# Will this change to a Trainium2 kernel pass its check?

The kernel runs 4 model parts in a row (eva02, gmlpl, whispd, pythia410) on the 8 cores of one Trainium2 chip. It is written with Tile and Bass and kept as a source tree under src/, which a build step joins into one file. The check builds it, runs it in the instruction-level simulator with the race detector on, and compares the outputs with a reference. The source before the change passes.

## The change

~~~diff
--- a/src/eva02/own.py
+++ b/src/eva02/own.py
@@ -33,24 +33,31 @@
     t = s.pool(env.nc.gpsimd.tensor_tensor(out=w.xo[:], in0=w.x1[:], in1=high(w.x1), op=Alu.subtract))
     s.keep(t, w.x1, w.xo)
 def seed_ffn(env, s, p, k, w, pair, whole):
-    eye = k.ident[:w.own, :w.own]
-    seeds = [(k.ones[:, :w.own], p.brow[1])] + [(eye, high(w.x1)), (eye, w.xo)] * whole
-    t = seed_rows(env, s, env.arena.pair(pair, 512, w.own), seeds)
+    eye = k.ident[:32, :32]
+    seeds = [(k.ones[:, :32], p.brow[1])] + [(eye, high(w.x1)), (eye, w.xo)] * whole
+    t = seed_rows(env, s, env.arena.pair(pair, 512, 32), seeds)
     s.keep(t, p.brow[1], k.ones, env.arena.pairs[pair])
     if whole:
         s.keep(t, w.x1, w.xo, k.ident)
 def sum_ffn(env, s, k, w, pair):
-    ps = env.arena.pair(pair, 512, w.own)
-    ticks = add_rows(env, s, k, ps, w.land, w.n, 16)
+    ps = env.arena.pair(pair, 512, 32)
+    ticks = add_rows(env, s, k, ps, w.land, 2, 16)
     s.keep(ticks[-1], w.land, k.picks[16][0])
     return ps, ticks
-def add_residual(env, s, w, ps, ticks, pair):
+def add_residual(env, s, w, pair, ticks, rows=slice(0, 32)):
     for h in range(2):
         cols = slice(h * 512, (h + 1) * 512)
         wait(env.nc.vector, ticks[h])
-        t = s.dve(env.nc.vector.tensor_tensor(out=w.out[:, cols], in0=ps[:, h, :], in1=w.x1[:, cols], op=Alu.add))
+        t = s.dve(env.nc.vector.tensor_tensor(out=w.out[rows, cols], in0=env.arena.pair(pair)[rows, h, :], in1=w.x1[rows, cols], op=Alu.add))
     s.keep(t, w.out, w.x1, env.arena.pairs[pair])
     return t
+def rest(env, s, p, k, w, pair):
+    rows = slice(32, 48)
+    ps = env.arena.pair(pair)[rows]
+    seed_rows(env, s, ps, [(k.ones[:, :16], p.brow[1])])
+    ticks = add_rows(env, s, k, ps, w.land[:, 2:3, :], 1, 16)
+    s.keep(ticks[-1], w.land, k.picks[16][0], p.brow[1], k.ones)
+    add_residual(env, s, w, pair, ticks, rows)
 def copy_out(env, s, w, ps, ready, pair):
     for h in range(2):
         wait(env.nc.scalar, ready[h])
--- a/src/eva02/pieces.py
+++ b/src/eva02/pieces.py
@@ -7,9 +7,12 @@
     def down(self, fill):
         for j in range(c.FFK):
             fill.add(lambda s, bank, j=j: self.turn_hidden(s, bank, j))
-        for i in range(self.w.n):
+        for i in range(self.w.n - 1):
             for h in range(2):
                 fill.add(lambda s, bank, i=i, h=h: self.down_half(s, bank, i, h), needs=i + h == 0)
+    def rest(self, fill):
+        for h in range(2):
+            fill.add(lambda s, bank, h=h: self.down_half(s, bank, self.w.n - 1, h))
     def turn_hidden(self, s, bank, j):
         nc, p, w = self.nc, self.p, self.w
         ps = self.env.arena.bank16(bank, w.n * 128, c.FFW)
--- a/src/eva02/steps.py
+++ b/src/eva02/steps.py
@@ -146,8 +146,11 @@
         else:
             own.seed_ffn(env, s, p, k, w, pair, False)
             ps, ticks = own.sum_ffn(env, s, k, w, pair)
-            done = own.add_residual(env, s, w, ps, ticks, pair)
+            done = own.add_residual(env, s, w, pair, ticks)
             norm.stats(s, w.out[:].rearrange("p (h n) -> p h n", h=2), [done, None], w.out)
+def finish_rest(env, k, p, pair):
+    with Section(env, "eva_out_rest") as s:
+        own.rest(env, s, p, k, p.w["b"], pair)
 def store(env, w):
     for i in w.slots:
         t = c.ORDER[i]
--- a/src/gmlpl/steps.py
+++ b/src/gmlpl/steps.py
@@ -43,7 +43,8 @@
         done = between(s)
         warm(env, s, k, 3)
         wait(env.nc.tensor, done)
-        env.fill.put(s, 4, (7, 3, 2))
+        env.fill.put(s, 3, (7, 3, 2))
+        warm(env, s, k, 1)
         normed = spatial.norm_gate(env, s, p, w, mv)
         mixed = spatial.mix(env, s, p, k, w, (4, 5, 6), normed, ps_done)
         s.keep(mixed, pairs[2], pairs[3], w.u)
--- a/src/schedule.py
+++ b/src/schedule.py
@@ -44,7 +44,6 @@
     eva.project(env, k, e, pipe)
     Source(env, w, k, env.fill)
     eload.third(env, e, stream)
-    wload.ffn_weights(env, w, stream)
     with meet(env, "a", ea.land[:]) as m:
         eva.attend(env, pipe, 4, turn_over=True)
         m.scatter(ea.part[:], a=16)
@@ -73,6 +72,7 @@
         m.scatter(ea.part[:], a=16)
     eva.gate_and_seeds(env, k, e, 1)
     gload.wout(env, g, stream, after=eb.ht)
+    wload.ffn_weights(env, w, stream)
     with meet(env, "a", ga.rows[:], env.y0[0:2]) as m:
         eva.finish(env, k, e, "a", 1, OwnNorm(env, ga))
         m.gather(ga.xn[:], SPREAD, a=16)
@@ -93,8 +93,9 @@
     wload.output_weights(env, w, stream, "o", after=ga.st_all)
     gmlp.project_main(env, k, g, "a")
     eva.collect_hidden(env, k, e, "b")
-    EvaPieces(env, e, k, eb).down(env.fill)
-    with meet(env, "a", w.land[:, 0, :], ga.land[:], w.xb[:], env.y1[0:2], eb.land[:], w.mg[:]) as m:
+    down = EvaPieces(env, e, k, eb)
+    down.down(env.fill)
+    with meet(env, "a", w.land[:, 0, :], ga.land[:], w.xb[:], env.y1[0:2], eb.land[:, 0:2, :], w.mg[:]) as m:
         gmlp.mix(env, k, g, lambda s: normalize(env, s, eb, None))
         m.scatter(g.part3[:], whisp.TO_OWNERS, a=wc.OWN)
         gmlp.partials(env, k, g)
@@ -106,7 +107,7 @@
         m.gather(ga.out[:], TO_DRAM, a=16)
         pload.keys(env, q, stream, pcache.CHUNKS[:3], after=w.xb)
         whisp.self_norm(env, k, w)
-        m.scatter(eb.part[:], a=16)
+        m.scatter(eb.part[:, 0:2, :], a=16)
         whisp.self_attend(env, k, w)
         m.gather(w.mix[:], STATS)
     enter = Enter(env, g, k, gb)
@@ -131,9 +132,11 @@
     eva.columns(env, k, q.cols)
     pythia.turn_keys(env, k, q, pcache.CHUNKS[:3])
     pcache.clear(env, q)
-    with meet(env, "a", w.land[:, 0, :], w.y[:]) as m:
+    down.rest(env.fill)
+    with meet(env, "a", w.land[:, 0, :], eb.land[:, 2:3, :], w.y[:]) as m:
         whisp.feed_forward(env, k, w)
         m.scatter(w.pd[:], whisp.TO_OWNERS, a=wc.OWN)
+        m.scatter(eb.part[:, 2:3, :], a=16)
         whisp.seed_finish(env, k, w)
         gmlp.norm_gate(env, k, g, "b")
         pythia.turn_keys(env, k, q, pcache.CHUNKS[3:], (4, 5), (0, 1, 2))
@@ -141,6 +144,7 @@
         m.gather(w.y2own[:], whisp.TO_ALL)
     pload.values(env, q, stream, 0, after=w.y)
     pload.values(env, q, stream, 1)
+    eva.finish_rest(env, k, e, 1)
     pcache.tables(env, q)
     GmlpPieces(env, g, k, gb).output(env.fill)
     eva.pieces(env, 3)
--- a/src/whispd/enter.py
+++ b/src/whispd/enter.py
@@ -10,7 +10,6 @@
     nc = env.nc
     ps = env.arena.pair(pair, 384, c.OWN)
     seed_rows(env, s, ps, [(k.ones[:, :c.OWN], bias), (k.ident[:c.OWN, :c.OWN], p.x0)])
-    env.fill.put(s, 1)
     ticks = add_rows(env, s, k, ps, p.land, 1, c.OWN)
     s.keep(ticks[-1], p.land, p.x0, bias, k.picks[c.OWN][0], k.ident, k.ones)
     wait(nc.vector, ticks[0])
--- a/src/whispd/steps.py
+++ b/src/whispd/steps.py
@@ -75,7 +75,7 @@
         s.keep(s.now("pe"), p.xn)
         prime(env, s, k, Act.Gelu_apprx_tanh)
         hid = ffn.up(env, s, p, (0, 1, 2), ready)
-        warm(env, s, k, 1)
+        env.fill.put(s, 2, (7, 6))
         ffn.down_partial(env, s, p, 2, hid, ready)
         s.keep(hid, env.arena.pairs[0], env.arena.pairs[1])
 def seed_finish(env, k, p):
~~~

## Review

The change splits the eva b feed-forward reduction into two scatters and moves fill pieces between steps. Which steps follow in the meet at line 97, where eb.land and env.y1[0:2] are received together, and which steps touch eb or the fill after it?

~~~text
$ cat -n src/schedule.py | sed -n '104,183p'
104	        eva.pieces(env, 2, (7, 5))
105	        gmlp.finish(env, k, g, "a", ea.out, 1)
106	        m.gather(ga.out[:], TO_DRAM, a=16)
107	        pload.keys(env, q, stream, pcache.CHUNKS[:3], after=w.xb)
108	        whisp.self_norm(env, k, w)
109	        m.scatter(eb.part[:], a=16)
110	        whisp.self_attend(env, k, w)
111	        m.gather(w.mix[:], STATS)
112	    enter = Enter(env, g, k, gb)
113	    with meet(env, "a", gb.rows[:], w.pays[:]) as m:
114	        norm = OwnNorm(env, gb)
115	        eva.finish(env, k, e, "b", 2, norm)
116	        whisp.cross_enter(env, k, w, lambda s: norm.apply(s, eb.out, None))
117	        m.gather(gb.xn[:], SPREAD, a=16)
118	        whisp.cross_attend(env, k, w)
119	        m.scatter(w.pay[:], "R (S a) n -> S a R n", a=wc.OWN)
120	    wload.output_weights(env, w, stream, "co", after=w.mixt)
121	    pload.keys(env, q, stream, pcache.CHUNKS[3:])
122	    with meet(env, "a", w.xn[:], gb.st_all[:]) as m:
123	        whisp.join(env, k, w, enter)
124	        pload.attention_weights(env, q, stream, after=w.fm)
125	        pload.down(env, q, stream, 1)
126	        m.gather(w.xn2[:], whisp.TO_ALL)
127	        m.gather(gb.st_rows[:], STATS)
128	    pload.up(env, q, stream, after=w.xn)
129	    pload.bias_rows(env, q, stream)
130	    gmlp.store(env, ga)
131	    eva.columns(env, k, q.cols)
132	    pythia.turn_keys(env, k, q, pcache.CHUNKS[:3])
133	    pcache.clear(env, q)
134	    with meet(env, "a", w.land[:, 0, :], w.y[:]) as m:
135	        whisp.feed_forward(env, k, w)
136	        m.scatter(w.pd[:], whisp.TO_OWNERS, a=wc.OWN)
137	        whisp.seed_finish(env, k, w)
138	        gmlp.norm_gate(env, k, g, "b")
139	        pythia.turn_keys(env, k, q, pcache.CHUNKS[3:], (4, 5), (0, 1, 2))
140	        whisp.finish(env, k, w)
141	        m.gather(w.y2own[:], whisp.TO_ALL)
142	    pload.values(env, q, stream, 0, after=w.y)
143	    pload.values(env, q, stream, 1)
144	    pcache.tables(env, q)
145	    GmlpPieces(env, g, k, gb).output(env.fill)
146	    eva.pieces(env, 3)
147	    with meet(env, "a", gb.land[:], env.y0[2:5], q.land[:, 0, :], env.y1[2:4], q.y[:]) as m:
148	        pythia.tokens(env, k, q, w.y)
149	        eva.pieces(env, len(env.fill.left))
150	        m.scatter(gb.part[:], a=16)
151	        m.gather(eb.out[:], TO_DRAM, a=16)
152	        pythia.attend(env, k, q)
153	        m.scatter(q.part[:], whisp.TO_OWNERS, a=pc.OWN)
154	        whisp.store(env, w)
155	        eva.store(env, eb)
156	        gmlp.finish(env, k, g, "b", eb.out, 2)
157	        m.gather(gb.out[:], TO_DRAM, a=16)
158	        pythia.finish(env, k, q)
159	        m.gather(q.yown[:], whisp.TO_ALL)
160	    gmlp.store(env, gb)
161	    pythia.store(env, q)
162	def run(tc, ins, outs):
163	    env = Env(tc, ins, outs, ZONES)
164	    nc = env.nc
165	    env.y0 = nc.dram_tensor("y0_all", [ec.SLOTS, 128, ec.D], dt.bfloat16)
166	    env.y1 = nc.dram_tensor("y1_all", [gc.TILES, 128, gc.D], dt.bfloat16)
167	    with tc.manual_schedule(engines=ORDERED):
168	        k = Constants(env, env.arena["const"])
169	        stream, env.fill = Stream(env), Fill(env)
170	        e, g = EvaPlan(env, k), GmlpPlan(env, k)
171	        env.block_diagonal = env.arena["wave_a"].end - 9216
172	        w = WhispPlan(env, k)
173	        q = PythiaPlan(env, k)
174	        program(env, k, stream, e, g, w, q)
~~~

The change cuts the last slot out of EvaPieces.down into rest. How does src/eva02/pieces.py write eb.part and release what it reads?

~~~text
$ cat -n src/eva02/pieces.py | sed -n '1,60p'
1	from concourse.mybir import ActivationFunctionType as Act
2	from src.common.section import wait
3	from src.eva02 import config as c
4	class Pieces:
5	    def __init__(self, env, p, k, w):
6	        self.env, self.nc, self.p, self.k, self.w = env, env.nc, p, k, w
7	    def down(self, fill):
8	        for j in range(c.FFK):
9	            fill.add(lambda s, bank, j=j: self.turn_hidden(s, bank, j))
10	        for i in range(self.w.n):
11	            for h in range(2):
12	                fill.add(lambda s, bank, i=i, h=h: self.down_half(s, bank, i, h), needs=i + h == 0)
13	    def turn_hidden(self, s, bank, j):
14	        nc, p, w = self.nc, self.p, self.w
15	        ps = self.env.arena.bank16(bank, w.n * 128, c.FFW)
16	        for i in range(w.n):
17	            tr = nc.tensor.transpose(ps[:, i * 128:(i + 1) * 128], w.hid[:, i, j * c.FFW:(j + 1) * c.FFW], self.k.ident[:])
18	        t = s.pe(tr)
19	        yield
20	        wait(nc.scalar, t)
21	        u = s.act(nc.scalar.activation(out=w.hidt[:, j, :], in_=ps, func=Act.Identity, scale=p.cols2("g_hid", j), bias=p.cols2("b_hid", j)))
22	        s.keep(t, w.hid, self.k.ident)
23	        s.keep(u, w.hidt, p.cols2.cols)
24	        return u
25	    def down_half(self, s, bank, i, h):
26	        nc, p, w, cols = self.nc, self.p, self.w, slice(h * 512, (h + 1) * 512)
27	        ps = self.env.arena.bank(bank)
28	        for j in range(c.FFK):
29	            mm = nc.tensor.matmul(ps, lhsT=w.hidt[:, j, i * 128:(i + 1) * 128], rhs=p.wdown[:, j, cols], start=j == 0, stop=j == c.FFK - 1)
30	        t = s.pe(mm)
31	        yield
32	        wait(nc.scalar, t)
33	        u = s.act(nc.scalar.copy(w.part[:, i, cols], ps))
34	        s.keep(t, w.hidt, p.wdown)
35	        s.keep(u, w.part)
36	        return u
~~~

The hazards are bytes of wdown reused early and a partial w.out read by norm.stats. Where does the eva plan put these tiles?

~~~text
$ cat -n src/eva02/plan.py | sed -n '1,80p'
1	from src.common.arena import F32
2	from src.common.columns import Columns
3	from src.common.norm import NormBuffers, STATS
4	from src.eva02 import config as c
5	class Plan:
6	    def __init__(self, env, k):
7	        a, s = env.arena, env.src
8	        t = a["front"].take
9	        self.x = [t(f"e_x{i}", [128, c.D]) for i in range(c.SLOTS)]
10	        self.xn = [t(f"e_xn{i}", [128, c.D]) for i in range(c.SLOTS)]
11	        self.ht = t("e_ht", [128, c.KT, c.TOKENS])
12	        self.wk, self.wq, self.wv = (t(f"e_w{n}", [128, c.KT, c.COLS]) for n in "kqv")
13	        self.cs = t("e_cs", [128, 2, c.SLOTS, 32])
14	        self.csx = t("e_csx", [128, 2, c.SLOTS, 128])
15	        self.ga16 = t("e_ga16", [128, 2, c.KT])
16	        self.ga = t("e_ga", [128, 2, c.KT], F32)
17	        self.raw = t("e_rawk", [128, c.TOKENS])
18	        self.ln1 = [NormBuffers(a["front"], f"e_ln1_{i}", 128, c.D, k.power) for i in range(c.SLOTS)]
19	        self.turnsin = [t("e_turnsin0", [128, c.TOKENS])]
20	        a["front"].rewind()
21	        self.wgu = t("e_wgu", [128, c.KT, 2, c.FF])
22	        self.wdown = t("e_wdown", [c.FFW, c.FFK, c.D])
23	        t = a["main"].take
24	        self.brow = [None, t("e_brow1", [1, c.D])]
25	        self.bgu = t("e_bgu", [1, 2, c.FF])
26	        self.silu = [t(f"e_silu{i}", [128, c.FF]) for i in range(2)]
27	        vec = [(n, s("eva02_" + n), 128) for n in ("g_m", "b_m")] + [(n, s("eva02_" + n), c.FFW) for n in ("g_hid", "b_hid")]
28	        self.cols2 = Columns(env, a["main"], "e2", 6, vec)
29	        env.main_free = a["main"].at
30	        self.brow[0] = t("e_brow0", [1, c.D])
31	        self.cos = t("e_cos", [128, c.TOKENS])
32	        self.sin = t("e_sin", [128, c.TOKENS])
33	        self.rot = t("e_rot", [128, 128])
34	        self.turnsin.append(t("e_turnsin1", [128, 384]))
35	        self.bq8 = t("e_bq8", [128, 1], F32)
36	        self.kk = t("e_kk", [128, c.TOKENS])
37	        self.v = t("e_v", [128, c.SLOTS, c.COLS])
38	        self.neg = [t(f"e_neg{i}", [128, 1], F32) for i in range(2)]
39	        self.sum = [t(f"e_sum{i}", [128, 1], F32) for i in range(2)]
40	        self.p = [t(f"e_p{i}", [128, c.TOKENS]) for i in range(2)]
41	        self.pt = [t(f"e_pt{i}", [128, c.TOKENS]) for i in range(2)]
42	        self.wo = t("e_wo", [128, c.D])
43	        self.w = {w: Wave(env, a["wave_" + w], k, w) for w in c.WAVES}
44	        self.cols = Columns(env, a["main"], "e", 6, [(n, s("eva02_" + n), 128) for n in ("b_q", "b_k", "b_v")])
45	class Wave:
46	    def __init__(self, env, zone, k, w):
47	        t, n, own = zone.take, len(c.WAVES[w]), c.own_rows(w)
48	        self.name, self.slots, self.own, self.n = w, c.WAVES[w], own, n
49	        self.land = t(f"e_land_{w}", [128, n, c.D])
50	        self.rows = t(f"e_rows_{w}", [128, n, c.D])
51	        self.ht = t(f"e_ht2_{w}", [128, c.KT, n * 128])
52	        self.part = t(f"e_part_{w}", [128, n, c.D])
53	        self.raw = t(f"e_raw_{w}", [128, n * 128])
54	        self.q = t(f"e_q_{w}", [128, n * 128])
55	        self.mixt = t(f"e_mixt_{w}", [128, n * 128])
56	        self.xo = t(f"e_xo_{w}", [own, c.D])
57	        self.x1 = t(f"e_x1_{w}", [own, c.D], F32)
58	        self.xn = t(f"e_xn2_{w}", [own, c.D])
59	        self.ln = NormBuffers(zone, f"e_ln2_{w}", own, c.D, k.power)
60	        self.hid = t(f"e_hid_{w}", [128, n, c.FF])
61	        self.hst = t(f"e_hst_{w}", [128, n, STATS], F32)
62	        self.st_rows = t(f"e_str_{w}", [n * STATS, 128], F32)
63	        self.st_all = t(f"e_sta_{w}", [n * STATS, 8, 128], F32)
64	        self.mv = t(f"e_mv_{w}", [128, n, 2], F32)
65	        self.hidt = t(f"e_hidt_{w}", [c.FFW, c.FFK, n * 128])
66	        self.out = env.arena["link"].take(f"e_out_{w}", [own, c.D])
~~~

The fill receives new pieces and changed put counts. Where in src/ are Fill and every user of it, and where are OwnNorm and Stream?

~~~text
$ grep -rnE 'fill\b|class Fill|class (Meet|Stream|OwnNorm|Enter)\b|def (meet|normalize)\b' src
src/gmlpl/steps.py:46:        env.fill.put(s, 4, (7, 3, 2))
src/gmlpl/enter.py:3:class OwnNorm:
src/gmlpl/pieces.py:6:class Enter:
src/gmlpl/pieces.py:10:            env.fill.add(lambda s, bank, kt=kt: self.turn(s, bank, kt))
src/gmlpl/pieces.py:12:            env.fill.add(lambda s, bank, i=i: self.gate(s, bank, i), needs=i == 0)
src/gmlpl/pieces.py:14:            env.fill.add(lambda s, bank, m=m: self.main(s, bank, m))
src/gmlpl/pieces.py:66:    def output(self, fill):
src/gmlpl/pieces.py:68:            fill.add(lambda s, bank, m=m: self.mix(s, bank, m))
src/gmlpl/pieces.py:71:                fill.add(lambda s, bank, i=i, h=h: self.partial(s, bank, i, h), needs=i + h == 0)
src/gmlpl/spatial.py:17:        t = s.pool(nc.gpsimd.affine_select(out=diag, in_=diag, pattern=[[1, 128]], compare_op=Alu.is_ge, fill=0.0, base=0, channel_multiplier=-1))
src/schedule.py:45:    Source(env, w, k, env.fill)
src/schedule.py:96:    EvaPieces(env, e, k, eb).down(env.fill)
src/schedule.py:145:    GmlpPieces(env, g, k, gb).output(env.fill)
src/schedule.py:149:        eva.pieces(env, len(env.fill.left))
src/schedule.py:169:        stream, env.fill = Stream(env), Fill(env)
src/common/warm.py:17:class Fill:
src/common/section.py:38:            self.env.fill.settle(self)
src/common/stream.py:2:class Stream:
src/common/constants.py:14:        nc.gpsimd.affine_select(out=self.ident32[:], in_=self.ident32[:], pattern=[[-1, 128]], compare_op=Alu.is_equal, fill=0.0, base=0, channel_multiplier=1)
src/common/exchange.py:18:def meet(env, stream, *dsts):
src/whispd/source.py:5:    def __init__(self, env, p, k, fill):
src/whispd/source.py:8:            fill.add(lambda s, bank, kt=kt: self.turn(s, bank, kt))
src/whispd/source.py:11:                fill.add(lambda s, bank, g=g, h=h: self.keys(s, bank, g, h), needs=g + h == 0)
src/whispd/source.py:13:            fill.add(lambda s, bank, i=i: self.values(s, bank, i))
src/whispd/steps.py:19:        env.fill.put(s, len(env.fill.left), (7, 5))
src/whispd/steps.py:54:        env.fill.put(s, 2, (7, 6))
src/whispd/steps.py:60:            env.fill.put(s, 2, (7, 6))
src/whispd/steps.py:66:        env.fill.put(s, len(env.fill.left), (6, 7))
src/whispd/enter.py:13:    env.fill.put(s, 1)
src/whispd/load.py:25:    nc.gpsimd.affine_select(out=p.mask[:], in_=p.mask[:], pattern=[[-1, c.T]], compare_op=Alu.is_ge, fill=c.MASK, base=0, channel_multiplier=1)
src/whispd/cross_attention.py:18:    env.fill.put(s, 1, hold=True)
src/whispd/cross_attention.py:25:    env.fill.settle(s)
src/pythia410/steps.py:12:        env.fill.put(s, 2) or warm(env, s, k, 8)
src/pythia410/steps.py:15:        env.fill.put(s, 1) or warm(env, s, k, 2)
src/pythia410/attention.py:14:    env.fill.put(s, 1) or warm(env, s, k, 3)
src/eva02/steps.py:57:            env.fill.put(s, n, banks)
src/eva02/steps.py:100:        env.fill.put(s, 1)
src/eva02/steps.py:106:        env.fill.put(s, len(env.fill.left))
src/eva02/steps.py:124:            env.fill.put(s, 2)
src/eva02/steps.py:142:            env.fill.put(s, 1)
(52 lines in all)
~~~

OwnNorm lies in src/gmlpl/enter.py. How many rows of eb.out do stats and apply read?

~~~text
$ cat -n src/gmlpl/enter.py | sed -n '1,60p'
1	from src.common.norm import row_apply, row_stats
2	from src.gmlpl import config as c
3	class OwnNorm:
4	    def __init__(self, env, w):
5	        self.env, self.w = env, w
6	    def stats(self, s, sums, ticks, home):
7	        sums = [(sums[:c.OWN, 0, :], ticks[0]), (sums[:c.OWN, 1, :c.D - 512], ticks[1])]
8	        self.section, self.ready = s, row_stats(self.env, s, self.w.ln, sums, c.EPS)
9	        s.keep(self.w.ln.read, home)
10	        return self.w.ln.read
11	    def apply(self, s, x, ready):
12	        ready = [self.ready, ready] if s is self.section else None
13	        done = row_apply(self.env, s, self.w.ln, self.w.xn[:], x[:c.OWN, :c.D], ready)
14	        s.keep(done, self.w.xn, x)
~~~

The change moves the pieces into feed_forward. What do self_norm, feed_forward and the other steps in src/whispd/steps.py do, and in what order do they take fill pieces?

~~~text
$ cat -n src/whispd/steps.py | sed -n '1,80p'
1	from concourse.mybir import ActivationFunctionType as Act
2	from src.common.norm import row_norm
3	from src.common.own import add_rows, seed_rows
4	from src.common.section import Section, wait
5	from src.common.warm import prime, warm
6	from src.whispd import config as c
7	from src.whispd import cross_attention, enter, ffn, self_attention
8	from src.whispd.block import back, heads_t, low_part, norm_sum, seed, turn
9	TO_OWNERS = "R (S a) n -> S (R a) n"
10	TO_ALL = "R a n -> S (R a) n"
11	def enter_rows(env, k, p, bias, pair, idle=0):
12	    with Section(env, "whisp_enter") as s:
13	        warm(env, s, k, idle)
14	        enter.own_rows(env, s, p, k, bias, pair)
15	def self_norm(env, k, p):
16	    with Section(env, "whisp_norm") as s:
17	        t = row_norm(env, s, [p.ln[0]], [(p.xb[:], p.xn[:], None)], c.EPS)
18	        s.keep(t, p.xb, p.xn)
19	        env.fill.put(s, len(env.fill.left), (7, 5))
20	def self_attend(env, k, p):
21	    with Section(env, "whisp_self") as s:
22	        ready = turn(env, s, p, k, p.xn, p.ht, (4, 6), "g_a", "b_a", None)
23	        warm(env, s, k, 3)
24	        s.keep(ready, p.xn)
25	        prime(env, s, k, Act.Exp)
26	        got = self_attention.project(env, s, p, k, ready)
27	        self_attention.attend(env, s, p, k, *got)
28	def cross_enter(env, k, p, beside):
29	    with Section(env, "whisp_cross_in") as s:
30	        ps = env.arena.pair(0, 384, c.T)
31	        seed(env, k, ps, c.T, p.brow[0], [(k.ident[:c.T, :c.T], p.xb)])
32	        s.keep(self_attention.turn_mix(env, s, p, k, 5), p.mixt)
33	        s.keep(s.now("pe"), p.brow[0], p.xb, k.ones, env.arena.pairs[0])
34	        beside(s)
35	def cross_attend(env, k, p):
36	    a = env.arena
37	    with Section(env, "whisp_cross") as s:
38	        ps = a.pair(0, 384, c.T)
39	        ticks = back(env, s, ps, p.mixt, p.wo, None)
40	        s.keep(ticks[-1], p.mixt, p.wo)
41	        t = norm_sum(env, s, p.ln[1], ps, ticks, p.hi, p.xn)
42	        warm(env, s, k, 6)
43	        ready = turn(env, s, p, k, p.xn, p.ht, (4, 6), "g_c", "b_c", t)
44	        low = low_part(env, s, ps, p.hi, p.lo)
45	        s.keep(ready, p.xn)
46	        prime(env, s, k, Act.Exp)
47	        qs = heads_t(env, s, p, p.q, p.wcq, p.ht, (2, 3), "b_cq", 0.125, ready=ready)
48	        s.keep(s.now("pe"), p.wcq, p.ht)
49	        cross_attention.attend(env, s, p, k, [qs, low, ready])
50	def join(env, k, p, other):
51	    a = env.arena
52	    with Section(env, "whisp_join") as s:
53	        prime(env, s, k, Act.Exp)
54	        env.fill.put(s, 2, (7, 6))
55	        ps = a.pair(0, 384, c.OWN)
56	        mine = k.own[c.OWN][:]
57	        seed(env, k, ps, c.OWN, p.brow[1], [(mine, p.hi), (mine, p.lo)])
58	        def beside():
59	            prime(env, s, k, Act.Gelu_apprx_tanh)
60	            env.fill.put(s, 2, (7, 6))
61	        t = cross_attention.join(env, s, p, beside)
62	        u = cross_attention.turn_mix(env, s, p, k, 4, t)
63	        ticks = back(env, s, ps, p.cmixt, p.wco, u)
64	        s.keep(ticks[-1], p.cmixt, p.wco, p.brow[1], p.hi, p.lo, k.own[c.OWN], k.ones)
65	        t = norm_sum(env, s, p.ln[2], ps, ticks, p.oh, p.xn2)
66	        env.fill.put(s, len(env.fill.left), (6, 7))
67	        low = low_part(env, s, ps, p.oh, p.ol)
68	        other.out(s, 5, other.stats(s))
69	        s.keep(t, p.xn2)
70	        s.keep(low, a.pairs[0])
71	def feed_forward(env, k, p, idle=0):
72	    with Section(env, "whisp_ffn") as s:
73	        warm(env, s, k, idle)
74	        ready = turn(env, s, p, k, p.xn, p.ht, (4, 6), "g_m", "b_m", None)
75	        s.keep(s.now("pe"), p.xn)
76	        prime(env, s, k, Act.Gelu_apprx_tanh)
77	        hid = ffn.up(env, s, p, (0, 1, 2), ready)
78	        warm(env, s, k, 1)
79	        ffn.down_partial(env, s, p, 2, hid, ready)
80	        s.keep(hid, env.arena.pairs[0], env.arena.pairs[1])
~~~

Pythia tiles are loaded while the late pieces of eva b now run. Where does src/pythia410/plan.py place its tiles, and do any lie on wave_b, on front wdown or on main brow1?

~~~text
$ cat -n src/pythia410/plan.py | sed -n '1,80p'
1	from src.common.arena import F32
2	from src.common.columns import Columns
3	from src.common.norm import NormBuffers
4	from src.pythia410 import config as c
5	class Plan:
6	    def __init__(self, env, k):
7	        a, s = env.arena, env.src
8	        zone = a["wave_a"]
9	        zone.rewind()
10	        self.kt = zone.take("p_kt", [128, c.B, c.KEYS])
11	        self.kc = [zone.take(f"p_kc{i}", [128, c.CHUNK, c.COLS]) for i in range(c.B // c.CHUNK)]
12	        assert zone.at <= env.block_diagonal
13	        zone.rewind(env.block_diagonal)
14	        self.qd = zone.take("p_qd", [128, c.B, 2 * c.B])
15	        a["front"].rewind()
16	        self.vc = [a["front"].take(f"p_vc{i}", [128, n, c.COLS]) for i, n in enumerate(c.SPLIT)]
17	        self.wdown = [None, a["front"].take("p_wdown1", [128, c.FK, c.D // 2])]
18	        assert a["front"].at <= env.gmlp_weights
19	        a["front"].rewind(env.gmlp_positions[0])
20	        self.wdown[0] = a["front"].take("p_wdown0", [128, c.FK, c.D // 2])
21	        assert a["front"].at <= env.gmlp_positions[1]
22	        zone = a["side"]
23	        zone.rewind()
24	        t = zone.take
25	        self.wqkv = t("p_wqkv", [128, c.KT, 3, c.COLS])
26	        self.wo = t("p_wo", [128, c.D])
27	        self.bqkv = t("p_bqkv", [1, 3, c.COLS])
28	        self.cs = t("p_cs", [c.B, 2, c.ROT])
29	        self.tab = t("p_tab", [c.B, 2, 4, c.ROT])
30	        self.ha = t("p_ha", [128, c.KT, c.B])
31	        self.hm = t("p_hm", [128, c.KT, c.B])
32	        vec = [(n, s("pythia410_" + n), 128) for n in ("g_a", "b_a", "g_m", "b_m", "b_up")]
33	        self.cols = Columns(env, zone, "p", 6, vec)
34	        assert zone.at <= env.whisp_kept
35	        zone.rewind(env.whisp_source[0])
36	        self.brow = [t(f"p_brow{i}", [1, c.D]) for i in range(2)]
37	        assert zone.at <= env.whisp_source[1]
38	        zone.rewind(env.whisp_outputs)
39	        self.wup = t("p_wup", [128, c.KT, c.FF])
40	        self.hid = t("p_hid", [128, c.FK, c.B])
41	        zone = a["main"]
42	        zone.rewind(env.main_free)
43	        t = zone.take
44	        self.part = t("p_part", [c.B, c.D])
45	        self.land = t("p_land", [c.B, 1, c.D])
46	        assert zone.at <= env.whisp_y[0]
47	        zone.rewind(env.whisp_y[1])
48	        self.x = t("p_x", [c.B, c.D])
49	        self.xn = t("p_xn", [c.B, c.D])
50	        self.ln = NormBuffers(zone, "p_ln", c.B, c.D, k.power)
51	        self.rt = t("p_rt", [c.B, 4, 4, c.ROT], F32)
52	        self.qkv = t("p_qkv", [c.B, 3, c.COLS])
53	        self.vt = t("p_vt", [128, c.B])
54	        self.neg = t("p_neg", [2 * c.B, 1], F32)
55	        self.sum = t("p_sum", [2 * c.B, 1], F32)
56	        self.p = t("p_p", [2 * c.B, c.KEYS])
57	        self.pt = t("p_pt", [128, 2 * c.B])
58	        self.pn = t("p_pn", [1, 2 * c.B])
59	        self.new = t("p_new", [128, c.B], F32)
60	        self.mixt = t("p_mixt", [128, c.B])
61	        self.yown = t("p_yown", [c.OWN, c.D])
62	        self.y = t("p_y", [c.B, c.D])
~~~

The pythia plan lays vc and p_wdown1 over front's e_wgu and e_wdown. Which sizes does src/eva02/config.py give?

~~~text
$ cat -n src/eva02/config.py | sed -n '1,40p'
1	ORDER = (1, 2, 3, 4, 0)
2	SLOTS = len(ORDER)
3	TOKENS = 128 * SLOTS
4	D = 1024
5	KT = D // 128
6	HEADS = 2
7	HD = 64
8	COLS = HEADS * HD
9	FF = 336
10	FFK, FFW = 3, 112
11	EPS = 1e-6
12	WAVES = {"a": (0, 1), "b": (2, 3, 4)}
13	ALL8 = ("core_a", "core_b", "hbm")
14	SHARDS = {
15	    "eva02_w_q": (None, ALL8), "eva02_w_k": (None, ALL8), "eva02_w_v": (None, ALL8),
16	    "eva02_b_q": (ALL8,), "eva02_b_k": (ALL8,), "eva02_b_v": (ALL8,),
17	    "eva02_w_o": (ALL8, None),
18	    "eva02_w_gate": (None, ALL8), "eva02_w_up": (None, ALL8), "eva02_b_gate": (ALL8,), "eva02_b_up": (ALL8,),
19	    "eva02_g_hid": (ALL8,), "eva02_b_hid": (ALL8,), "eva02_w_down": (ALL8, None),
20	}
21	def own_rows(wave):
22	    return 16 * len(WAVES[wave])
~~~

The offsets of p_vc and p_wdown1 in front need the pythia sizes. Which values do SPLIT, COLS, FK, D, B and OWN have in src/pythia410/config.py?

~~~text
$ cat -n src/pythia410/config.py | sed -n '1,40p'
1	ALL8 = ("core_a", "core_b", "hbm")
2	D = 1024
3	KT = D // 128
4	B = 48
5	OWN = 6
6	HD = 64
7	COLS = 128
8	PAST = 128
9	KEYS = PAST + 1
10	FF = 512
11	FK = FF // 128
12	ROT = 8
13	EPS = 1e-5
14	CHUNK = 8
15	SPLIT = (40, 8)
16	SHARDS = {
17	    "pythia410_w_q": (None, ALL8), "pythia410_w_k": (None, ALL8), "pythia410_w_v": (None, ALL8),
18	    "pythia410_b_q": (ALL8,), "pythia410_b_k": (ALL8,), "pythia410_b_v": (ALL8,),
19	    "pythia410_k_past": (None, ALL8, None, None), "pythia410_v_past": (None, ALL8, None, None),
20	    "pythia410_w_o": (ALL8, None), "pythia410_w_up": (None, ALL8), "pythia410_b_up": (ALL8,), "pythia410_w_down": (ALL8, None),
21	}
~~~

The rows that OwnNorm reads need the gmlp sizes. Which value does OWN have in src/gmlpl/config.py?

~~~text
$ cat -n src/gmlpl/config.py | sed -n '1,40p'
1	ALL8 = ("core_a", "core_b", "hbm")
2	D = 768
3	KT = D // 128
4	CH = 384
5	CK = CH // 128
6	INNER = 3072
7	TILES = 4
8	TOKENS = 128 * TILES
9	EPS = 1e-5
10	WAVES = {"a": (0, 1), "b": (2, 3)}
11	OWN = 32
12	SHARDS = {"gmlpl_g_s0": (ALL8,), "gmlpl_b_s0": (ALL8,), "gmlpl_w_out0": (ALL8, None)}
~~~

FFK 3, D 1024, FF 336 put e_wdown at 10752 to 16896 of front; SPLIT (40, 8), COLS 128, FK 4 and D 1024 put p_wdown1 at 12288 to 16384, inside it. Which tile does pload.down with 1 write, with what wait, and what else in the pythia loads writes front?

~~~text
$ grep -rnE 'def |stream\.load|after=|wdown|vc\b' src/pythia410/load.py
2:def rows(tile, past, first, n):
4:def keys(env, p, stream, chunks, after=None):
5:    stream.load(*[rows(p.kc[i], env.src("pythia410_k_past"), i * c.CHUNK, c.CHUNK) for i in chunks], after=after)
6:def values(env, p, stream, part, after=None):
7:    stream.load(rows(p.vc[part], env.src("pythia410_v_past"), part * c.SPLIT[0], c.SPLIT[part]), after=after)
8:def by_k(env, n):
10:def attention_weights(env, p, stream, after=None):
14:    stream.load(small, [(p.wqkv, p.wqkv[:, :, i, :], by_k(env, n)) for i, n in enumerate(("q", "k", "v"))], [(p.wo, p.wo[:], s("pythia410_w_o"))], after=after)
15:def up(env, p, stream, after=None):
16:    stream.load([(p.wup, p.wup[:], by_k(env, "up"))], after=after)
17:def down(env, p, stream, h, after=None):
18:    stream.load([(p.wdown[h], p.wdown[h][:], by_k(env, "down")[:, :, h * 512:(h + 1) * 512])], after=after)
19:def bias_rows(env, p, stream):
20:    stream.load([(p.brow[i], p.brow[i][:], env.src("pythia410_b_" + n).unsqueeze(0)) for i, n in enumerate(("o", "down"))])
~~~

The loads all pass through Stream, which the grep placed at src/common/stream.py line 2. Does load wait on a prior reader of other tiles at the same bytes, and what does after do?

~~~text
$ cat -n src/common/stream.py | sed -n '1,40p'
1	RING = 12
2	class Stream:
3	    def __init__(self, env, ring=RING):
4	        self.env = env
5	        self.sems = [env.tc.alloc_semaphore(f"load_{i}") for i in range(ring)]
6	        self.next = 0
7	        self.queues = {"sp": env.nc.sync, "act": env.nc.scalar}
8	    def load(self, *groups, queue="sp", after=None):
9	        issue = self.queues[queue]
10	        done = {}
11	        with self.env.tc.tile_critical(name="load", done=done):
12	            if after is not None:
13	                issue.keepalive_nop([issue.lower_ap(after[:])])
14	            for group in groups:
15	                sem = self.sems[self.next % len(self.sems)]
16	                self.next += 1
17	                count = 0
18	                for _, out, src in group:
19	                    issue.dma_start(out=out, in_=src).then_inc(sem, 16)
20	                    count += 16
21	                done[(sem, count)] = list({id(t): t[:] for t, _, _ in group}.values())
22	                if after is not None:
23	                    done[(sem, count)].append(after[:])
24	                    after = None
~~~

Load writes all of p_wdown1 with no after. e_wdown would be overwritten before rest. How does the check on the changed kernel report it?

## Verdict

1. The change moves the third slot's down_half of eva b from the fill emptied by self_norm to the fill in feed_forward, schedule.py line 135. pieces.py line 29 reads p.wdown there.
2. eva plan lines 20 to 22 put e_wgu at 0 and e_wdown behind 8*2*336*2 = 10752 bytes of front; e_wdown takes 3*1024*2 = 6144, so 10752 to 16896.
3. pythia plan lines 15 to 17 restart front: p_vc takes (40+8)*128*2 = 12288; p_wdown1 takes 4*512*2 = 4096, so 12288 to 16384, inside e_wdown.
4. schedule.py line 125 loads p_wdown1. Before, every down_half stood ahead of it. Now two stand behind it, and neither load nor stream.py restores e_wdown. They multiply with pythia's weights: a read of another tensor's bytes. This weighs most.
5. Norm of partial eb.out is closed: gmlpl/enter.py lines 7 and 13 read 32 rows.
6. Open: the moved ffn_weights and the matmul at partition 32 were not followed. The simulator's wording for step 4 is not shown; bad read is likely, wrong values second.

Forecast: bad read.

## The check

~~~text
tile_stack_eva02_gmlpl_whispd_pythia410.py: 50 modules, 2734 lines
E   concourse.bass_interp.WorkerFailure: Worker process crashed during simulation: 1 (exit code 1), 2 (exit code 1), 3 (exit code 1), 4 (exit code 1), 5 (exit code 1), 6 (exit code 1), 7 (exit code 1), 8 (exit code 1)
E   Worker 1 raised RuntimeError: Attempt to read data for sbuf tensor timed_kernel/e_wdown_147 (id: 49) accessed memory that's potentially conflicting with
E     - timed_kernel/p_wdown1_327 (debug: Some(OpDebugInfo(OpDebugInfoData { op_name: None, tensorizer_id: None, filename: Some("tile_stack_eva02_gmlpl_whispd_pythia410.py"), lineno: Some(103), bass_funcname: Some("common_arena__Zone.take"), kernel_name: Some("test_tile_stack_eva02_gmlpl_whispd_pythia410:timed_kernel"), 
E    [len(self.mem_ids) = 259]
E   caused by RuntimeError: in instruction I-2917: OpDebugInfo(OpDebugInfoData { op_name: None, tensorizer_id: None, filename: Some("tile_stack_eva02_gmlpl_whispd_pythia410.py"), lineno: Some(699), bass_funcname: Some("eva02_pieces__Pieces.down_half"), kernel_name: Some("test_tile_stack_eva02_gmlpl_whispd_pythia410:timed_kernel"), 
E   (The other workers' errors are in this exception's `raised`, and on stderr.)
1 failed
~~~

## Finding the cause

The run answered: down_half's read of e_wdown met bytes last written through p_wdown1. The cure is to hold that load back behind the two late reads. Which lines in src/pythia410 read wdown?

~~~text
$ grep -rnE 'wdown|def (finish|attend|tokens|tables)\b' src/pythia410
src/pythia410/output.py:27:        nc.tensor.matmul(ps[:, h, :], lhsT=p.hid[:, m, :], rhs=p.wdown[h][:, m, :], start=m == 0, stop=False)
src/pythia410/output.py:37:    s.keep(ticks[1], p.hid, *p.wdown, p.mixt, p.wo)
src/pythia410/output.py:39:def finish(env, s, p, k, pair):
src/pythia410/plan.py:17:        self.wdown = [None, a["front"].take("p_wdown1", [128, c.FK, c.D // 2])]
src/pythia410/plan.py:20:        self.wdown[0] = a["front"].take("p_wdown0", [128, c.FK, c.D // 2])
src/pythia410/steps.py:8:def tokens(env, k, p, y, idle=0):
src/pythia410/steps.py:22:def attend(env, k, p):
src/pythia410/steps.py:27:def finish(env, k, p, idle=0):
src/pythia410/cache.py:27:def tables(env, p):
src/pythia410/load.py:18:    stream.load([(p.wdown[h], p.wdown[h][:], by_k(env, "down")[:, :, h * 512:(h + 1) * 512])], after=after)
~~~

Does check.log name any other tensor than e_wdown and p_wdown1 in a conflict?

~~~text
$ grep -rnE 'conflicting with|uninitialized|Race|- timed_kernel|Worker [0-9] raised' check.log
33:RuntimeError: Attempt to read data for sbuf tensor timed_kernel/e_wdown_147 (id: 49) accessed memory that's potentially conflicting with
53:RuntimeError: Attempt to read data for sbuf tensor timed_kernel/e_wdown_147 (id: 49) accessed memory that's potentially conflicting with
73:RuntimeError: Attempt to read data for sbuf tensor timed_kernel/e_wdown_147 (id: 49) accessed memory that's potentially conflicting with
93:RuntimeError: Attempt to read data for sbuf tensor timed_kernel/e_wdown_147 (id: 49) accessed memory that's potentially conflicting with
113:RuntimeError: Attempt to read data for sbuf tensor timed_kernel/e_wdown_147 (id: 49) accessed memory that's potentially conflicting with
133:RuntimeError: Attempt to read data for sbuf tensor timed_kernel/e_wdown_147 (id: 49) accessed memory that's potentially conflicting with
153:RuntimeError: Attempt to read data for sbuf tensor timed_kernel/e_wdown_147 (id: 49) accessed memory that's potentially conflicting with
173:RuntimeError: Attempt to read data for sbuf tensor timed_kernel/e_wdown_147 (id: 49) accessed memory that's potentially conflicting with
190:E   Worker 1 raised RuntimeError: Attempt to read data for sbuf tensor timed_kernel/e_wdown_147 (id: 49) accessed memory that's potentially conflicting with
191:E     - timed_kernel/p_wdown1_327 (debug: Some(OpDebugInfo(OpDebugInfoData { op_name: None, tensorizer_id: None, filename: Some("tile_stack_eva02_gmlpl_whispd_pythia410.py"), lineno: Some(103), bass_funcname: Some("common_arena__Zone.take"), kernel_name: Some("test_tile_stack_eva0
~~~

Which lines carry the load of p_wdown1, the late rest and the pload.values calls in the changed src/schedule.py?

~~~text
$ cat -n src/schedule.py | sed -n '110,168p'
110	        m.scatter(eb.part[:, 0:2, :], a=16)
111	        whisp.self_attend(env, k, w)
112	        m.gather(w.mix[:], STATS)
113	    enter = Enter(env, g, k, gb)
114	    with meet(env, "a", gb.rows[:], w.pays[:]) as m:
115	        norm = OwnNorm(env, gb)
116	        eva.finish(env, k, e, "b", 2, norm)
117	        whisp.cross_enter(env, k, w, lambda s: norm.apply(s, eb.out, None))
118	        m.gather(gb.xn[:], SPREAD, a=16)
119	        whisp.cross_attend(env, k, w)
120	        m.scatter(w.pay[:], "R (S a) n -> S a R n", a=wc.OWN)
121	    wload.output_weights(env, w, stream, "co", after=w.mixt)
122	    pload.keys(env, q, stream, pcache.CHUNKS[3:])
123	    with meet(env, "a", w.xn[:], gb.st_all[:]) as m:
124	        whisp.join(env, k, w, enter)
125	        pload.attention_weights(env, q, stream, after=w.fm)
126	        pload.down(env, q, stream, 1)
127	        m.gather(w.xn2[:], whisp.TO_ALL)
128	        m.gather(gb.st_rows[:], STATS)
129	    pload.up(env, q, stream, after=w.xn)
130	    pload.bias_rows(env, q, stream)
131	    gmlp.store(env, ga)
132	    eva.columns(env, k, q.cols)
133	    pythia.turn_keys(env, k, q, pcache.CHUNKS[:3])
134	    pcache.clear(env, q)
135	    down.rest(env.fill)
136	    with meet(env, "a", w.land[:, 0, :], eb.land[:, 2:3, :], w.y[:]) as m:
137	        whisp.feed_forward(env, k, w)
138	        m.scatter(w.pd[:], whisp.TO_OWNERS, a=wc.OWN)
139	        m.scatter(eb.part[:, 2:3, :], a=16)
140	        whisp.seed_finish(env, k, w)
141	        gmlp.norm_gate(env, k, g, "b")
142	        pythia.turn_keys(env, k, q, pcache.CHUNKS[3:], (4, 5), (0, 1, 2))
143	        whisp.finish(env, k, w)
144	        m.gather(w.y2own[:], whisp.TO_ALL)
145	    pload.values(env, q, stream, 0, after=w.y)
146	    pload.values(env, q, stream, 1)
147	    eva.finish_rest(env, k, e, 1)
148	    pcache.tables(env, q)
149	    GmlpPieces(env, g, k, gb).output(env.fill)
150	    eva.pieces(env, 3)
151	    with meet(env, "a", gb.land[:], env.y0[2:5], q.land[:, 0, :], env.y1[2:4], q.y[:]) as m:
152	        pythia.tokens(env, k, q, w.y)
153	        eva.pieces(env, len(env.fill.left))
154	        m.scatter(gb.part[:], a=16)
155	        m.gather(eb.out[:], TO_DRAM, a=16)
156	        pythia.attend(env, k, q)
157	        m.scatter(q.part[:], whisp.TO_OWNERS, a=pc.OWN)
158	        whisp.store(env, w)
159	        eva.store(env, eb)
160	        gmlp.finish(env, k, g, "b", eb.out, 2)
161	        m.gather(gb.out[:], TO_DRAM, a=16)
162	        pythia.finish(env, k, q)
163	        m.gather(q.yown[:], whisp.TO_ALL)
164	    gmlp.store(env, gb)
165	    pythia.store(env, q)
166	def run(tc, ins, outs):
167	    env = Env(tc, ins, outs, ZONES)
168	    nc = env.nc
~~~

The grep showed p_wdown1 read at src/pythia410/output.py line 27; check.log names e_wdown and p_wdown1 alone among conflict lines, and schedule.py lines 126, 135 and 146 place load, late rest and values. Does holding the load back to line 146 cure the conflict?

The message names a read of e_wdown in eva02 down_half whose bytes were last written through p_wdown1. In front, e_wdown takes 10752 to 16896 and p_wdown1 12288 to 16384. schedule.py line 126 loads p_wdown1 inside the meet of whisp.join. Before the change, self_norm at source line 108 emptied the fill, so each down_half of eva b stood ahead of that load. The change's down.rest at line 135 adds two down_half pieces, which the new put in feed_forward at line 137 runs behind the load. They read pythia's weights as eva's. The load must stand behind feed_forward, as the p_vc loads at lines 145 and 146 already do.

~~~diff
--- a/src/schedule.py
+++ b/src/schedule.py
@@ -123,7 +123,6 @@
     with meet(env, "a", w.xn[:], gb.st_all[:]) as m:
         whisp.join(env, k, w, enter)
         pload.attention_weights(env, q, stream, after=w.fm)
-        pload.down(env, q, stream, 1)
         m.gather(w.xn2[:], whisp.TO_ALL)
         m.gather(gb.st_rows[:], STATS)
     pload.up(env, q, stream, after=w.xn)
@@ -144,6 +143,7 @@
         m.gather(w.y2own[:], whisp.TO_ALL)
     pload.values(env, q, stream, 0, after=w.y)
     pload.values(env, q, stream, 1)
+    pload.down(env, q, stream, 1)
     eva.finish_rest(env, k, e, 1)
     pcache.tables(env, q)
     GmlpPieces(env, g, k, gb).output(env.fill)
~~~

The conflict on e_wdown likely goes, since p_wdown1 is then written after the last down_half and before its first read in the pythia output. The check likely passes; the likeliest remaining trouble is the matmul output at partition 32, which has not been followed to its end.

~~~text
tile_stack_eva02_gmlpl_whispd_pythia410.py: 50 modules, 2734 lines
Relative error of output 0 in the simulator: 5.331e-03
Relative error of output 1 in the simulator: 6.434e-03
Relative error of output 2 in the simulator: 7.829e-03
Relative error of output 3 in the simulator: 8.282e-03
1 passed
~~~

The fix was run again with one part left out at a time (lines of the changed kernel):
- src/schedule.py:126: needed; without it: E   concourse.bass_interp.WorkerFailure: Worker process crashed during simulation: 1 (exit code 1), 2 (exit code 1), 3 (exit code 1), 4 (exit code 1), 5 (exit code 1), 6 (exit code 1), 7 (exit code 1)
- src/schedule.py:147: needed; without it: E   concourse.bass_interp.WorkerFailure: Worker process crashed during simulation: 1 (exit code 1), 2 (exit code 1), 3 (exit code 1), 4 (exit code 1), 5 (exit code 1), 6 (exit code 1), 7 (exit code 1)

## Why

In src/eva02/plan.py e_wdown takes bytes 10752 to 16896 of the front zone; src/pythia410/plan.py rewinds that zone and puts p_wdown1 at 12288 to 16384, inside it. The change moved the last slot's two down_half pieces of eva b into the fill put of feed_forward, behind the load of p_wdown1 that src/schedule.py issues in the meet of whisp.join. The check stopped in down_half: a read of e_wdown met bytes last written through p_wdown1. Moving that load behind pload.values, and changing nothing else, made the check pass. With either half of the patch left out the run crashed, but the printed lines do not name the tensors there.

With p_wdown1 inside e_wdown, the order that loaded p_wdown1 ahead of two down_half pieces failed, and the two orders that loaded it after every down_half passed.

Read before the verdict: src/schedule.py:104-183, src/eva02/pieces.py:1-60, src/eva02/plan.py:1-80, src/gmlpl/enter.py:1-60, src/whispd/steps.py:1-80, src/pythia410/plan.py:1-80, src/eva02/config.py:1-40, src/pythia410/config.py:1-40, src/gmlpl/config.py:1-40, src/common/stream.py:1-40.
